# Will this change to a Trainium2 kernel pass its check?

The kernel runs 3 model parts in a row (internlm, longf, tinymoe) on the 8 cores of one Trainium2 chip. It is written with Tile and Bass and kept as a source tree under src/, which a build step joins into one file. The check builds it, runs it in the instruction-level simulator with the race detector on, and compares the outputs with a reference. The source before the change passes.

## The change

~~~diff
--- a/src/internlm/gather.py
+++ b/src/internlm/gather.py
@@ -17,21 +17,14 @@
     g, s = k.nc.gpsimd, k.s
     for arm in g.switch_core_id(n=IDS):
         signal(g, arm, 0, getattr(s, f"{name}{rank(arm)}"), s.sts)
-def spin(k):
-    g = k.nc.gpsimd
-    for _ in range(20):
-        for arm in g.switch_core_id(n=IDS):
-            for _ in range(8):
-                g.nop()
-def hear_pool(k, names):
-    g, s = k.nc.gpsimd, k.s
-    for arm in g.switch_core_id(n=IDS):
+def hear_sp(k, names):
+    sp, s = k.nc.sync, k.s
+    for arm in sp.switch_core_id(n=IDS):
         if rank(arm) == 0:
             for name in names:
                 for r in range(8):
-                    g.wait_ge(getattr(s, f"{name}{r}"), 1)
-                    g.memset(k.t.tb, 0.0).then_inc(s.mk, 1)
-                    g.wait_ge(s.mk, 8 * names.index(name) + r + 1)
+                    sp.wait_ge(getattr(s, f"{name}{r}"), 1)
+                    sp.drain()
 def sent_pool(k):
     k.nc.gpsimd.wait_ge(k.s.x1s, 8 * GROUP * (8 + 2 * 4))
 
--- a/src/internlm/plan.py
+++ b/src/internlm/plan.py
@@ -14,7 +14,7 @@
     "x": (A, (128, 5, 2048), BF), "wq": (A + 20480, (128, 16, 256), BF), "wk": (A + 28672, (128, 16, 128), BF), "wv": (A + 32768, (128, 16, 128), BF),
     "wo": (B, (128, 16, 1024), BF), "mixT": (B + 32768, (128, 8, 2, 160), BF),
 }
-LOCAL = "mk con sq tx xe acc rp ra ve kt ke sc mx ex rc nm pt te pv me oo ys nt nv zy".split()
+LOCAL = "con sq tx xe acc rp ra ve kt ke sc mx ex rc nm pt te pv me oo ys nt nv zy".split()
 REMOTE = ["x1r0", "x1r1", "y0c", "y0r"] + [f"{n}{r}" for n in ("pa", "pb", "pc") for r in range(8)]
 SENT = ["x1s", "y0cs", "y0s", "sts"]
 def load(k):
--- a/src/schedule.py
+++ b/src/schedule.py
@@ -9,11 +9,13 @@
 from src.tinymoe import plan as mplan
 def attention_sp(k):
     plan.load(k)
+    gather.hear_sp(k, ("pa", "pb"))
     lplan.load_heads(k)
     plan.load_output(k)
     lplan.load_big(k)
     lplan.load_small(k)
     mplan.load_small(k)
+    gather.hear_sp(k, ("pc",))
 def attention_pe(k):
     turn.pe(k, 0)
     turn.pe(k, 1)
@@ -125,18 +127,20 @@
     for n in range(3):
         output.dve(k, n)
 def attention_pool(k):
+    consts.pool(k)
+    k.nc.gpsimd.wait_ge(k.ring[8], 16)
     gather.tell(k, "pa")
-    gather.spin(k)
+    project.sums(k, 0, k.nc.gpsimd)
+    k.nc.gpsimd.wait_ge(k.ring[13], 16)
     gather.tell(k, "pb")
-    k.nc.gpsimd.wait_ge(k.s.sts, 2)
-    gather.hear_pool(k, ("pa", "pb"))
-    consts.pool(k)
-    project.sums(k, 0, k.nc.gpsimd)
     project.sums(k, 1, k.nc.gpsimd)
     gather.pool(k, 0)
     project.sums(k, 2, k.nc.gpsimd)
     gather.pool(k, 1)
     project.sums(k, 3, k.nc.gpsimd)
+    k.nc.gpsimd.wait_ge(k.s.acc, 5)
+    gather.tell(k, "pc")
+    k.nc.gpsimd.wait_ge(k.s.sts, 3)
     gather.pool(k, 2)
     gather.pool(k, 3)
     gather.pool(k, 4)
~~~

## Review

The change moves the rank-0 listening for pa and pb from the pool engine to the sync engine and adds pc. This first look asks what signal, tell and the rest of src/internlm/gather.py do before the change.

~~~text
$ cat -n src/internlm/gather.py | sed -n '1,80p'
1	from src.common.exchange import send, signal
2	from src.common.routes import IDS, order, rank, to_any
3	from src.internlm.config import FIRST, GROUP, OWN, tile_of
4	def pool(k, i):
5	    g, t, s = k.nc.gpsimd, k.t, k.s
6	    g.wait_ge(s.me, GROUP * (i + 1))
7	    for arm in g.switch_core_id(n=IDS):
8	        for peer in order(rank(arm)):
9	            for h in range(GROUP):
10	                to = t.mixT[:, rank(arm), h]
11	                if i == 0:
12	                    lo = 128 * h + FIRST * (tile_of(peer) - 1)
13	                    send(g, to_any(arm, peer), to[:, 0:FIRST], t.mine[:, 0, lo : lo + FIRST], s.x1r0, s.x1s)
14	                elif i == tile_of(peer):
15	                    send(g, to_any(arm, peer), to[:, FIRST:OWN], t.mine[:, i, 128 * h : 128 * h + 128], s.x1r1, s.x1s)
16	def tell(k, name):
17	    g, s = k.nc.gpsimd, k.s
18	    for arm in g.switch_core_id(n=IDS):
19	        signal(g, arm, 0, getattr(s, f"{name}{rank(arm)}"), s.sts)
20	def spin(k):
21	    g = k.nc.gpsimd
22	    for _ in range(20):
23	        for arm in g.switch_core_id(n=IDS):
24	            for _ in range(8):
25	                g.nop()
26	def hear_pool(k, names):
27	    g, s = k.nc.gpsimd, k.s
28	    for arm in g.switch_core_id(n=IDS):
29	        if rank(arm) == 0:
30	            for name in names:
31	                for r in range(8):
32	                    g.wait_ge(getattr(s, f"{name}{r}"), 1)
33	                    g.memset(k.t.tb, 0.0).then_inc(s.mk, 1)
34	                    g.wait_ge(s.mk, 8 * names.index(name) + r + 1)
35	def sent_pool(k):
36	    k.nc.gpsimd.wait_ge(k.s.x1s, 8 * GROUP * (8 + 2 * 4))
~~~

The printed lines show that tell signals rank 0 with semaphore name plus rank and increments sts locally, and hear_pool waits for each, then does a memset of tb at line 33. This look asks how plan.py places memory and semaphores and which ring entries plan.load makes.

~~~text
$ cat -n src/internlm/plan.py | sed -n '1,80p'
1	from src.common import stream
2	from src.common.arena import A, B, R1, R4
3	from src.common.routes import IDS, rank
4	from src.common.types import BF, F32
5	from src.internlm.config import BIG_O, CHUNKS, FIRST, LOAD_XO, TILES, columns_of, tile_of
6	PLACES = {
7	    "gain": (R1, (128, 16), BF), "cs": (R1 + 32, (128, 2, 5, 64), BF), "ssq": (R1 + 1312, (128, 8), F32), "rms": (R1 + 1344, (128, 8), F32),
8	    "lnv": (R1 + 1376, (128, 8), F32), "stat": (R1 + 1408, (128, 16, 4), F32), "rot": (R1 + 1664, (128, 2, 4, 3, 64), F32),
9	    "qk": (R1 + 7808, (128, 2, 3, 128), BF), "qkT": (R1 + 9344, (128, 3, 640), BF), "v": (R1 + 13184, (128, 5, 128), BF), "hT": (R1 + 14464, (128, 2, 16, 128), BF),
10	    "p": (R1 + 22656, (128, 2, 640), BF), "pn": (R1 + 25216, (128, 2, 640), BF), "pT": (R1 + 27776, (128, 2, 640), BF),
11	    "mine": (R1 + 30336, (128, 5, 256), BF), "xo": (R1 + 32896, (128, 1024), BF), "xo0": (R1 + 34944, (32, 1024), BF),
12	    "yT": (R1 + 36992, (128, 8, 128), BF), "yT0": (R1 + 39040, (128, 8, 32), BF), "yn": (R1 + 39552, (128, 1024), BF), "yn0": (R1 + 30336, (32, 1024), BF),
13	    "junk": (R4, (128, 2048), BF), "y0": (R1 + 1664, (128, 5, 2048), BF),
14	    "x": (A, (128, 5, 2048), BF), "wq": (A + 20480, (128, 16, 256), BF), "wk": (A + 28672, (128, 16, 128), BF), "wv": (A + 32768, (128, 16, 128), BF),
15	    "wo": (B, (128, 16, 1024), BF), "mixT": (B + 32768, (128, 8, 2, 160), BF),
16	}
17	LOCAL = "mk con sq tx xe acc rp ra ve kt ke sc mx ex rc nm pt te pv me oo ys nt nv zy".split()
18	REMOTE = ["x1r0", "x1r1", "y0c", "y0r"] + [f"{n}{r}" for n in ("pa", "pb", "pc") for r in range(8)]
19	SENT = ["x1s", "y0cs", "y0s", "sts"]
20	def load(k):
21	    nc, t, ins = k.nc, k.t, k.ins
22	    x = [(t.x[:, i], ins["internlm_x"][128 * i : 128 * i + 128, :]) for i in range(TILES)]
23	    by_chunk = lambda n: ins["internlm_" + n].rearrange("(p c) n -> p c n", c=CHUNKS)
24	    w = [(dst[:, 8 * h : 8 * h + 8], by_chunk(n)[:, 8 * h : 8 * h + 8]) for h in range(2) for dst, n in ((t.wq, "w_q"), (t.wk, "w_k"), (t.wv, "w_v"))]
25	    by_tile = lambda n: ins["internlm_" + n].rearrange("(i p) e -> p i e", p=128)
26	    gain = (t.gain, ins["internlm_g_a"].rearrange("(p c) -> p c", c=CHUNKS))
27	    turn = [(t.cs[:, 0], by_tile("cos")), (t.cs[:, 1], by_tile("sin"))]
28	    stream.small(nc, k.ring, 0, [*x[0:2], gain, *w, x[2], *turn, *x[3:5]])
29	    for j in range(LOAD_XO - 3, LOAD_XO + 1):
30	        nc.sync.wait_ge(k.ring[j % stream.RING], 16 * (j // stream.RING))
31	    for arm in nc.sync.switch_core_id(n=IDS):
32	        me = rank(arm)
33	        rows = [(t.xo, 128 * tile_of(me), 128), (t.xo0, FIRST * (tile_of(me) - 1), FIRST)]
34	        own = [(dst[:, to : to + n], ins["internlm_x"][r : r + m, lo : lo + n]) for dst, r, m in rows for lo, to, n in columns_of(me)]
35	        for j, (dst, src) in enumerate(own, LOAD_XO - 3):
36	            nc.sync.dma_start(dst, src).then_inc(k.ring[j % stream.RING], 16)
37	def load_output(k):
38	    nc, src = k.nc, k.ins["internlm_w_o"].rearrange("(c p) n -> p c n", p=128)
39	    for arm in nc.sync.switch_core_id(n=IDS):
40	        for j in BIG_O:
41	            (lo, to, n), (lo2, to2, n2) = columns_of(rank(arm))
42	            for a, b, m in ((lo, to, n), (lo2, to2, n2 // 2), (lo2 + n2 // 2, to2 + n2 // 2, n2 // 2)):
43	                nc.sync.dma_start(k.t.wo[:, 4 * j : 4 * j + 4, b : b + m], src[:, 4 * j : 4 * j + 4, a : a + m]).then_inc(k.big[j % stream.BIG], 16)
~~~

The printed lines of src/internlm/gather.py show the signals and waits of tell and hear_pool. This look asks in what order the engine programs in src/schedule.py run.

~~~text
$ cat -n src/schedule.py | sed -n '1,80p'
1	from src.common import consts, warm
2	from src.internlm import attend, deliver, gather, heads, norm, output, plan, project, turn
3	from src.longf import attend as lattend
4	from src.longf import finish, handover, mlp, parts, scatter
5	from src.longf import output as loutput
6	from src.longf import plan as lplan
7	from src.longf import project as lproject
8	from src.tinymoe import down, enter, experts, gates, reduce
9	from src.tinymoe import plan as mplan
10	def attention_sp(k):
11	    plan.load(k)
12	    lplan.load_heads(k)
13	    plan.load_output(k)
14	    lplan.load_big(k)
15	    lplan.load_small(k)
16	    mplan.load_small(k)
17	def attention_pe(k):
18	    turn.pe(k, 0)
19	    turn.pe(k, 1)
20	    project.pe(k, 0, 0, 16)
21	    project.pe(k, 1, 0, 8)
22	    turn.pe(k, 2)
23	    project.pe(k, 1, 8, 16)
24	    for i in range(2, 5):
25	        u = 2 * (i - 2)
26	        project.pe(k, i, 0, 3)
27	        if u:
28	            attend.mix_pe(k, u - 1)
29	        heads.pe(k, i - 2)
30	        project.pe(k, i, 3, 8)
31	        attend.scores_pe(k, u)
32	        attend.scores_pe(k, u + 1)
33	        if i < 4:
34	            turn.pe(k, i + 1)
35	        project.pe(k, i, 8, 12)
36	        if i == 4:
37	            heads.pe(k, 3)
38	        attend.turn_pe(k, u)
39	        project.pe(k, i, 12, 16)
40	        attend.mix_pe(k, u)
41	        attend.turn_pe(k, u + 1)
42	    attend.scores_pe(k, 6)
43	    attend.scores_pe(k, 7)
44	    attend.mix_pe(k, 5)
45	    heads.pe(k, 4)
46	    attend.turn_pe(k, 6)
47	    attend.scores_pe(k, 8)
48	    attend.scores_pe(k, 9)
49	    attend.mix_pe(k, 6)
50	    attend.turn_pe(k, 7)
51	    attend.mix_pe(k, 7)
52	    attend.turn_pe(k, 8)
53	    attend.turn_pe(k, 9)
54	    attend.mix_pe(k, 8)
55	    attend.mix_pe(k, 9)
56	    for n in range(3):
57	        output.pe(k, n)
58	    deliver.pe(k)
59	def attention_act(k):
60	    k.nc.scalar.preload_act_table_set("natural_log_exp_and_others")
61	    norm.act(k, 0)
62	    norm.act(k, 1)
63	    norm.act(k, 2)
64	    project.value_act(k, 0)
65	    for i in range(2, 5):
66	        u = 2 * (i - 2)
67	        heads.act(k, i - 2)
68	        project.value_act(k, i - 1)
69	        if i < 4:
70	            norm.act(k, i + 1)
71	        attend.exp_act(k, u)
72	        attend.exp_act(k, u + 1)
73	        if i == 4:
74	            heads.act(k, 3)
75	        attend.turned_act(k, u)
76	        attend.turned_act(k, u + 1)
77	    attend.exp_act(k, 6)
78	    attend.exp_act(k, 7)
79	    project.value_act(k, 4)
80	    heads.act(k, 4)
~~~

This look asks what attention_pool holds in the second part of src/schedule.py.

~~~text
$ cat -n src/schedule.py | sed -n '81,160p'
81	    attend.turned_act(k, 6)
82	    attend.turned_act(k, 7)
83	    attend.exp_act(k, 8)
84	    attend.exp_act(k, 9)
85	    attend.turned_act(k, 8)
86	    attend.turned_act(k, 9)
87	    deliver.act(k)
88	def attention_dve(k):
89	    for i in range(2):
90	        for b in range(2):
91	            turn.dve(k, i, b)
92	    project.products_dve(k, 0)
93	    turn.dve(k, 2, 0)
94	    turn.dve(k, 2, 1)
95	    for i in range(2, 5):
96	        u = 2 * (i - 2)
97	        project.products_dve(k, i - 1)
98	        if u:
99	            attend.mixed_dve(k, u - 1)
100	        attend.max_dve(k, u)
101	        attend.max_dve(k, u + 1)
102	        if i < 4:
103	            turn.dve(k, i + 1, 0)
104	        attend.weigh_dve(k, u)
105	        if i < 4:
106	            turn.dve(k, i + 1, 1)
107	        attend.weigh_dve(k, u + 1)
108	        attend.mixed_dve(k, u)
109	    project.products_dve(k, 4)
110	    project.sums(k, 4, k.nc.vector)
111	    attend.max_dve(k, 6)
112	    attend.max_dve(k, 7)
113	    attend.mixed_dve(k, 5)
114	    attend.weigh_dve(k, 6)
115	    attend.weigh_dve(k, 7)
116	    attend.mixed_dve(k, 6)
117	    attend.max_dve(k, 8)
118	    attend.max_dve(k, 9)
119	    attend.mixed_dve(k, 7)
120	    attend.weigh_dve(k, 8)
121	    attend.weigh_dve(k, 9)
122	    attend.mixed_dve(k, 8)
123	    attend.mixed_dve(k, 9)
124	    deliver.clear_dve(k)
125	    for n in range(3):
126	        output.dve(k, n)
127	def attention_pool(k):
128	    gather.tell(k, "pa")
129	    gather.spin(k)
130	    gather.tell(k, "pb")
131	    k.nc.gpsimd.wait_ge(k.s.sts, 2)
132	    gather.hear_pool(k, ("pa", "pb"))
133	    consts.pool(k)
134	    project.sums(k, 0, k.nc.gpsimd)
135	    project.sums(k, 1, k.nc.gpsimd)
136	    gather.pool(k, 0)
137	    project.sums(k, 2, k.nc.gpsimd)
138	    gather.pool(k, 1)
139	    project.sums(k, 3, k.nc.gpsimd)
140	    gather.pool(k, 2)
141	    gather.pool(k, 3)
142	    gather.pool(k, 4)
143	    deliver.credit_pool(k)
144	    handover.pool(k)
145	    gather.sent_pool(k)
146	UNITS = range(10, 16)
147	def longf_pe(k):
148	    warm.pe(k, 12, 6)
149	    for n in range(3):
150	        lproject.pe(k, n)
151	    for u in range(10, 14):
152	        lattend.scores_pe(k, u)
153	    for u in UNITS:
154	        lattend.turn_pe(k, u)
155	        if u > 10:
156	            lattend.mix_pe(k, u - 1)
157	        if u + 4 in UNITS:
158	            lattend.scores_pe(k, u + 4)
159	    lattend.mix_pe(k, 15)
160	def longf_act(k):
~~~

The printed lines of src/internlm/gather.py import send and signal from src.common.exchange. This look asks what signal emits: which engine, which bytes it writes and which semaphores it increments.

~~~text
$ cat -n src/common/exchange.py | sed -n '1,80p'
1	from src.common.routes import for_signal
2	def send(g, to, out, in_, recv, sent):
3	    pid, rid, mask = to
4	    g.remote_dma(out, in_, recv, sent, pid, rid, mask)
5	def signal(g, arm, peer, recv, sent):
6	    pid, rid, mask = for_signal(arm, peer)
7	    g.remote_sem_update(recv, sent, pid, rid, mask)
~~~

The printed lines of src/common/exchange.py show signal issuing remote_sem_update on the engine it is handed, gpsimd in tell, with no bytes written. The printed lines of src/internlm/plan.py show plan.load using stream.small over k.ring, starting at index 0, with x, gain, w and turn pieces. This look asks what src/internlm/project.py does in sums and which semaphores it waits on.

~~~text
$ cat -n src/internlm/project.py | sed -n '1,80p'
1	from src.common.stream import RING
2	from src.common.types import ACT, ALU
3	from src.internlm.config import CHUNKS, LOAD_SIN, LOAD_W
4	QKV = (("wq", 0, 256), ("wk", 256, 384), ("wv", 384, 512))
5	def pe(k, i, lo, hi):
6	    pe, t, acc = k.nc.tensor, k.t, k.bank[2 + i % 2]
7	    if lo == 0 and i >= 2:
8	        pe.wait_ge(k.s.rp, i - 1)
9	        pe.wait_ge(k.s.ve, i - 1)
10	    for c in range(lo, hi):
11	        if c % 8 == 0:
12	            pe.wait_ge(k.s.xe, 2 * i + c // 8 + 1)
13	        if c % 8 == 0 and i == 0:
14	            for j in range(LOAD_W[c // 8] - 2, LOAD_W[c // 8] + 1):
15	                pe.wait_ge(k.ring[j % RING], 16 * (j // RING + 1))
16	        for n, (w, a, b) in enumerate(QKV):
17	            last = pe.matmul(acc[:, a:b], t.hT[:, i % 2, c], getattr(t, w)[:, c], start=c == 0 and n == 0, stop=c == CHUNKS - 1, skip_group_check=True)
18	    if hi == CHUNKS:
19	        last.then_inc(k.s.acc, 1)
20	def products_dve(k, i):
21	    dve, t = k.nc.vector, k.t
22	    if i == 0:
23	        for j in (LOAD_SIN - 1, LOAD_SIN):
24	            dve.wait_ge(k.ring[j % RING], 16 * (j // RING + 1))
25	    if i >= 2:
26	        dve.wait_ge(k.s.ra, i - 1)
27	    dve.wait_ge(k.s.sq, 3 * i + 3)
28	    dve.wait_ge(k.s.acc, i + 1)
29	    heads = k.bank[2 + i % 2][:, 0:384].rearrange("t (h e) -> t h e", h=3)
30	    lo, hi = heads[:, :, 0:64], heads[:, :, 64:128]
31	    cos, sin = (t.cs[:, n, i].unsqueeze(1).to_broadcast([128, 3, 64]) for n in range(2))
32	    for n, (part, turn) in enumerate(((lo, cos), (hi, sin), (hi, cos), (lo, sin))):
33	        last = dve.scalar_tensor_tensor(t.rot[:, i % 2, n], part, t.rms[:, i : i + 1], turn, ALU.mult, ALU.mult)
34	    last.then_inc(k.s.rp, 1)
35	def sums(k, i, engine):
36	    t = k.t
37	    if i >= 2:
38	        engine.wait_ge(k.s.kt, i - 1)
39	    engine.wait_ge(k.s.rp, i + 1)
40	    rot, qk = t.rot[:, i % 2], t.qk[:, i % 2]
41	    engine.tensor_tensor(qk[:, :, 0:64], rot[:, 0], rot[:, 1], ALU.subtract)
42	    engine.tensor_tensor(qk[:, :, 64:128], rot[:, 2], rot[:, 3], ALU.add).then_inc(k.s.ra, 1)
43	def value_act(k, i):
44	    a, t = k.nc.scalar, k.t
45	    a.wait_ge(k.s.sq, 3 * i + 3)
46	    a.wait_ge(k.s.rp, i + 1)
47	    a.activation(t.v[:, i], k.bank[2 + i % 2][:, 384:512], ACT.Copy, scale=t.rms[:, i : i + 1]).then_inc(k.s.ve, 1)
~~~

The printed lines of src/internlm/plan.py show stream.small taking k.ring at line 28, and stream.RING used at lines 30 and 36; that size decides what ring[8] and ring[13] mean. This look asks how src/common/stream.py distributes loads over ring slots.

~~~text
$ cat -n src/common/stream.py | sed -n '1,60p'
1	RING, BIG, PARTS = 16, 4, 3
2	def semaphores(tc):
3	    return [tc.alloc_semaphore(f"ring{n}") for n in range(RING)], [tc.alloc_semaphore(f"big{n}") for n in range(BIG)]
4	def small(nc, ring, first, loads):
5	    for j, (dst, src) in enumerate(loads, first):
6	        if j >= RING:
7	            nc.sync.wait_ge(ring[j % RING], 16 * (j // RING))
8	        nc.sync.dma_start(dst, src).then_inc(ring[j % RING], 16)
9	def large(nc, big, first, loads):
10	    for j, (parts, credits) in enumerate(loads, first):
11	        assert len(parts) == PARTS
12	        if j >= BIG:
13	            nc.sync.wait_ge(big[j % BIG], 16 * PARTS * (j // BIG))
14	        for sem, value in credits:
15	            nc.sync.wait_ge(sem, value)
16	        for dst, src in parts:
17	            nc.sync.dma_start(dst, src).then_inc(big[j % BIG], 16)
~~~

The printed lines of src/common/stream.py place load j on ring[j % 16], and src/internlm/plan.py puts loads 0 to 13 there in order. Open hazards: blocked sync queue on rank 0, a count met by other increments, the sts wait, limits of remote_sem_update and drain. The printed lines show LOAD_W, LOAD_SIN and LOAD_XO used but not their values. This look asks which values the LOAD and BIG names carry across src.

~~~text
$ grep -rnE '^(LOAD|BIG|TILES|CHUNKS|GROUP|FIRST|OWN|R[0-9]|A,|B,|A |B )|LOAD_[A-Z]+.*=|IDS =|def for_signal|def order|def rank' src
src/tinymoe/config.py:5:CHUNKS = 12
src/tinymoe/config.py:10:LOAD_GATES, LOAD_GAIN = FIRST + BEFORE, FIRST + BEFORE + 1
src/tinymoe/plan.py:33:    stream.small(k.nc, k.ring, LOAD_GATES, [(k.t.gt, k.ins["tinymoe_gates"][:]), (k.t.gm, k.ins["tinymoe_g_m"].rearrange("(p c) -> p c", c=CHUNKS))])
src/internlm/config.py:2:TILES = 5
src/internlm/config.py:3:CHUNKS = 16
src/internlm/config.py:4:GROUP = 2
src/internlm/config.py:7:FIRST = 32
src/internlm/config.py:8:OWN = FIRST + 128
src/internlm/config.py:12:LOAD_X = (0, 1, 9, 12, 13)
src/internlm/config.py:13:LOAD_GAIN = 2
src/internlm/config.py:14:LOAD_W = (5, 8)
src/internlm/config.py:15:LOAD_SIN = 11
src/internlm/config.py:16:LOAD_XO = 17
src/internlm/config.py:17:LOADS = 18
src/internlm/config.py:18:BIG_O = (0, 1, 2, 3)
src/common/arena.py:3:R1 = CONST + 2880
src/common/arena.py:4:R2 = R1 + 43904
src/common/arena.py:5:R4 = R2 + 41504
src/common/arena.py:6:A = R4 + 10336
src/common/arena.py:8:B = A + 3 * PIECE
src/common/routes.py:4:IDS = 128
src/common/routes.py:7:def rank(arm):
src/common/routes.py:12:def order(me):
src/common/routes.py:20:def for_signal(arm, peer):
src/longf/config.py:3:CHUNKS = 6
src/longf/config.py:7:OWNERS = 2
src/longf/config.py:8:FIRST_UNIT = 10
src/longf/config.py:13:LOAD_QKV, LOAD_BQK, LOAD_BV, LOAD_BO, LOAD_VEC, LOAD_BUP, LOAD_BDOWN = (BEFORE + n for n in (2, 6, 7, 8, 16, 17, 18))
src/longf/config.py:14:LOADS = 19
src/longf/config.py:15:BIG_O, BIG_UP, BIG_DOWN, BIGS = 4, 5, 6, 7
src/build.py:155:LOADED = {}
~~~

The order of consts.pool has moved to the head of attention_pool, as the change shows. This look asks what src/common/consts.py does on the pool engine and whether it waits on anything.

~~~text
$ grep -rnE '.*' src/common/consts.py
1:from src.common.arena import CONST
2:from src.common.routes import IDS, rank
3:from src.common.types import ALU, BF, F32
4:NEG = -float(2**100)
5:PLACES = {
6:    "ident": (CONST, (128, 128), BF), "ones": (CONST + 256, (128, 128), BF), "causal": (CONST + 512, (128, 128), BF),
7:    "near": (CONST + 768, (128, 128), BF), "far": (CONST + 1024, (128, 128), BF), "zero": (CONST + 1280, (128, 128), BF),
8:    "pair": (CONST + 1536, (128, 128), F32), "pick": (CONST + 2048, (128, 64), BF), "place": (CONST + 2176, (128, 192), BF),
9:    "eps6": (CONST + 2560, (128, 1), F32), "eps5": (CONST + 2592, (128, 1), F32), "quarter": (CONST + 2624, (128, 128), BF),
10:}
11:EPS, IDENT, CAUSAL, PAIR, RANKED = 4, 7, 8, 12, 18
12:def pool(k):
13:    g, t, con = k.nc.gpsimd, k.t, k.s.con
14:    g.memset(t.ones, 1.0).then_inc(con, 1)
15:    g.memset(t.zero, 0.0).then_inc(con, 1)
16:    g.memset(t.eps6, 1e-6).then_inc(con, 1)
17:    g.memset(t.eps5, 1e-5).then_inc(con, 1)
18:    g.memset(t.pair, 0.0).then_inc(con, 1)
19:    g.memset(t.quarter, 0.25).then_inc(con, 1)
20:    g.wait_ge(con, 6)
21:    g.affine_select(t.ident, t.ones, [[-1, 128]], ALU.is_equal, 0.0, base=0, channel_multiplier=1).then_inc(con, 1)
22:    g.affine_select(t.causal, t.zero, [[-1, 128]], ALU.is_ge, NEG, base=0, channel_multiplier=1).then_inc(con, 1)
23:    g.affine_select(t.pick, t.ones[:, 0:64], [[-2, 64]], ALU.is_equal, 0.0, base=-1, channel_multiplier=1).then_inc(con, 1)
24:    for n, off in enumerate((0, 64, -64)):
25:        g.wait_ge(con, 9 + n)
26:        g.affine_select(t.pair, t.pair, [[-1, 128]], ALU.not_equal, 0.5, base=off, channel_multiplier=1).then_inc(con, 1)
27:    for arm in g.switch_core_id(n=IDS):
28:        me, way = rank(arm), 1 if rank(arm) < 4 else -1
29:        for mask, sign in ((t.near, way), (t.far, -way)):
30:            g.affine_select(mask, t.zero, [[-sign, 128]], ALU.is_ge, NEG, base=0, channel_multiplier=sign).then_inc(con, 1)
31:        for h in range(2):
32:            g.affine_select(t.place[:, 96 * h : 96 * h + 96], t.ones[:, 0:96], [[-2, 96]], ALU.is_equal, 0.0, base=64 * me - 1 - 64 * h, channel_multiplier=1).then_inc(con, 1)
33:    g.wait_ge(con, RANKED - 2)
34:    for lo, base, sign in ((0, 63, -1), (96, -64, 1)):
35:        g.affine_select(t.place[:, lo : lo + 96], t.place[:, lo : lo + 96], [[0, 96]], ALU.is_ge, 0.0, base=base, channel_multiplier=sign).then_inc(con, 1)
~~~

consts.pool waits solely on con, which its own instructions raise at lines 14 to 35. Pool now waits for acc 5 before gather.pool(2). This look asks which waits and increments heads.py holds, as heads.pe(0) to heads.pe(3) precede the fifth increment of acc.

~~~text
$ grep -rnE 'def [a-z_]+\(k|wait_ge|then_inc|if i |if b' src/internlm/heads.py
3:def turned(k, i):
4:    return k.bank16[4 if i < 3 else 1][:, 0:384].rearrange("e (h t) -> e h t", h=3)
5:def pe(k, i):
7:    if i in (1, 2):
8:        pe.wait_ge(k.s.te, 2 * i)
9:    if i == 3:
10:        pe.wait_ge(k.s.xe, 2 * TILES)
11:    if i >= 1:
12:        pe.wait_ge(k.s.ke, i)
13:    pe.wait_ge(k.s.ra, i + 1)
16:    last.then_inc(k.s.kt, 1)
17:def act(k, i):
19:    a.wait_ge(k.s.kt, i + 1)
22:    a.copy(t.qkT[:, 2, 128 * i : 128 * i + 128], rows[:, 2]).then_inc(k.s.ke, 1)
~~~

This look asks which semaphores turn.pe and turn.dve wait on before tile 0 is projected.

~~~text
$ cat -n src/internlm/turn.py | sed -n '1,30p'
1	from src.common.consts import IDENT
2	from src.common.stream import RING
3	from src.common.types import ALU
4	from src.internlm.config import CHUNKS, LOAD_GAIN, LOAD_X
5	def pe(k, i):
6	    pe, t, j = k.nc.tensor, k.t, LOAD_X[i]
7	    if i == 0:
8	        pe.wait_ge(k.s.con, IDENT)
9	    pe.wait_ge(k.ring[j % RING], 16 * (j // RING + 1))
10	    chunks = t.x[:, i].rearrange("t (p c) -> t c p", c=CHUNKS)
11	    for b in range(2):
12	        if i >= 1:
13	            pe.wait_ge(k.s.xe, 2 * (i - 1) + b + 1)
14	        for c in range(8):
15	            last = pe.transpose(k.bank16[b][:, 128 * c : 128 * c + 128], chunks[:, 8 * b + c], t.ident)
16	        last.then_inc(k.s.tx, 1)
17	def dve(k, i, b):
18	    dve, t = k.nc.vector, k.t
19	    if i == 0 and b == 0:
20	        dve.wait_ge(k.ring[LOAD_GAIN % RING], 16 * (LOAD_GAIN // RING + 1))
21	    if i >= 2:
22	        dve.wait_ge(k.s.acc, i - 1)
23	    dve.wait_ge(k.s.tx, 2 * i + b + 1)
24	    gain = t.gain[:, 8 * b : 8 * b + 8].unsqueeze(2).to_broadcast([128, 8, 128])
25	    dve.tensor_tensor(t.hT[:, i % 2, 8 * b : 8 * b + 8], k.bank16[b].rearrange("p (c t) -> p c t", c=8), gain, ALU.mult).then_inc(k.s.xe, 1)
~~~

The lines in project.py show one increment of acc. gather.pool(2) to (4) now stand behind acc 5. This look asks which lines of src wait on x1r or x1s and could need those sends earlier.

~~~text
$ grep -rnE 'x1r|x1s|x1\{|s\.y0c\b|s\.me\b|"me"|s\.con\b|s\.te\b' src
src/tinymoe/gates.py:9:    dve.wait_ge(k.s.con, IDENT)
src/tinymoe/gates.py:18:    pe.wait_ge(s.me, FIRST_UNIT + UNITS)
src/internlm/turn.py:8:        pe.wait_ge(k.s.con, IDENT)
src/internlm/norm.py:8:        a.wait_ge(k.s.con, EPS)
src/internlm/output.py:16:        pe.wait_ge(s.te, UNITS)
src/internlm/output.py:24:        pe.wait_ge(s.x1r0, EIGHT * CORES * GROUP)
src/internlm/output.py:25:        pe.wait_ge(s.x1r1, EIGHT * CORES * GROUP)
src/internlm/layer.py:90:    recv, sent = tc.alloc_semaphore("x1r", fresh=True), tc.alloc_semaphore("x1s")
src/internlm/plan.py:18:REMOTE = ["x1r0", "x1r1", "y0c", "y0r"] + [f"{n}{r}" for n in ("pa", "pb", "pc") for r in range(8)]
src/internlm/plan.py:19:SENT = ["x1s", "y0cs", "y0s", "sts"]
src/internlm/attend.py:26:    free = [(k.s.ke, TILES)] if u == 9 else [(k.s.te, u), (k.s.ke, min(u // GROUP + 1, 3))]
src/internlm/attend.py:32:    softmax.mix_pe(k, u, k.bank[7][:, 0:128], [k.t.v[:, j] for j in range(i + 1)], [(k.s.ve, i + 1), (k.s.me, u)])
src/internlm/deliver.py:13:            signal(g, arm, peer, s.y0c, s.y0cs)
src/internlm/deliver.py:23:    a.wait_ge(s.x1s, 8 * GROUP * (8 + 2 * 4))
src/internlm/deliver.py:32:    g.wait_ge(s.y0c, 1)
src/internlm/heads.py:8:        pe.wait_ge(k.s.te, 2 * i)
src/internlm/gather.py:6:    g.wait_ge(s.me, GROUP * (i + 1))
src/internlm/gather.py:13:                    send(g, to_any(arm, peer), to[:, 0:FIRST], t.mine[:, 0, lo : lo + FIRST], s.x1r0, s.x1s)
src/internlm/gather.py:15:                    send(g, to_any(arm, peer), to[:, FIRST:OWN], t.mine[:, i, 128 * h : 128 * h + 128], s.x1r1, s.x1s)
src/internlm/gather.py:36:    k.nc.gpsimd.wait_ge(k.s.x1s, 8 * GROUP * (8 + 2 * 4))
src/common/consts.py:13:    g, t, con = k.nc.gpsimd, k.t, k.s.con
src/common/softmax.py:40:    copy(k.t.pT[:, u % 2, 0:n], bank[:, 0:n]).then_inc(k.s.te, 1)
src/common/softmax.py:45:    pe.wait_ge(k.s.te, u + 1)
src/common/softmax.py:52:    copy(dst, mix).then_inc(k.s.me, 1)
src/longf/output.py:11:    pe.wait_ge(s.con, PAIR)
src/longf/mlp.py:9:    pe.wait_ge(s.te, FIRST_UNIT + UNITS)
src/longf/mlp.py:29:        pe.wait_ge(s.me, FIRST_UNIT + UNITS)
src/longf/attend.py:12:        free = [(k.s.ld, 3), (k.s.la, 3), (k.s.con, RANKED)]
src/longf/attend.py:25:    softmax.turn_pe(k, u, where(u)[2], k.bank16[4 - 2 * (u % 2)], [(k.s.te, u - 1)])
src/longf/attend.py:32:    softmax.mix_pe(k, u, mix_bank(k, u), [k.t.vv[:, j, 64 * h : 64 * h + 64] for j in range(n // 128)], [(k.s.me, max(u - 1, FIRST_UNIT))])
src/longf/scatter.py:6:    g.wait_ge(s.me, FIRST_UNIT + UNITS)
~~~

Waits on x1r0 and x1r1 stand in output.py lines 24 and 25, and on x1s in deliver.py line 23 and gather.py line 36, so none of those printed lines stands ahead of the fifth acc. Left unread are, among others, the drain on sync, norm.py, softmax.py and attend.py beyond their grep lines and remote-ring limits. Does the changed kernel pass the check?

## Verdict

1. The change moves rank 0's listening for pa and pb from pool to sync, adds pc, drops mk and the tb memset, and places the signals behind ring 8, ring 13 and acc 5.
2. Sync order: rank 0 now stops between plan.load and load_heads. pb needs loads 8 and 13 and sums(0). plan.py line 28 issues loads 0 to 13 before that stop. project.py lines 12 to 39 and turn.py lines 8 to 23 ask for those loads, con and local counts. No cycle shows.
3. pc needs acc 5. heads.py line 13 asks for ra up to 4 by then, and sums(0) to sums(3) stand ahead of the new wait on pool. The waits on x1r0 and x1r1 are in output.py lines 24 and 25, after project on PE. No cycle shows.
4. Counts: acc rises at project.py line 19, once per tile, five in total. Each pa, pb, pc name gets one signal. sts gets three and is waited for at 3. Ring 8 and ring 13 are reused only after sync waits for 16 (stream.py line 7).
5. Memory: signals carry no data. consts.pool waits only on con and now runs earlier. The memset of tb vanishes.
6. Weightiest risk: a blocked sync queue, closed by 2 and 3. Open, among others: drain on sync, remote-ring limits and norm.py; a failure there is less likely.

Forecast: passes.

## The check

~~~text
tile_stack_internlm_longf_tinymoe.py: 38 modules, 1463 lines
Relative error of output 0 in the simulator: 3.439e-03
Relative error of output 1 in the simulator: 5.620e-03
Relative error of output 2 in the simulator: 6.655e-03
1 passed
~~~

## What the pass rests on

The check passed with output errors up to 6.655e-03, which shows no cycle formed in that run. The choice under test is that plan.load stands ahead of hear_sp on sync. Does rank 0 hang in the run when the two lines in attention_sp change places?

The order of plan.load before gather.hear_sp in attention_sp guards rank 0 against waiting on itself. Its pool sends pa0 behind ring[8] >= 16, and load 8 of plan.load, on sync, raises that count. With hear_sp first, sync on rank 0 waits for pa0, its pool waits for ring[8], and the load that would release pool stands behind the wait on sync. The other cores should then stop in output.pe, which waits for rank 0's sends on x1r0.

~~~diff
--- a/src/schedule.py
+++ b/src/schedule.py
@@ -8,8 +8,8 @@
 from src.tinymoe import down, enter, experts, gates, reduce
 from src.tinymoe import plan as mplan
 def attention_sp(k):
+    gather.hear_sp(k, ("pa", "pb"))
     plan.load(k)
-    gather.hear_sp(k, ("pa", "pb"))
     lplan.load_heads(k)
     plan.load_output(k)
     lplan.load_big(k)
~~~

Deadlock in the run, likely not at the build: core 0 stuck with sync waiting for pa0 and gpsimd for ring8, the other cores likely stuck with PE waiting for x1r0.

~~~text
tile_stack_internlm_longf_tinymoe.py: 38 modules, 1463 lines
E   concourse.bass_interp.DeadlockException: Deadlock detected!
Core 2 deadlocked waiting for Sem121 (x1r0), sem=112 is_ge 128 in I-12810:  PE EventSemaphore wait:S[x1r0]>=128  layer=timed_kernel
Core 2 deadlocked waiting for Sem182 (nt), sem=0 is_ge 1 in I-13088: ACT TensorCopy wait:S[nt]>=1 out=[dt.bfloat16@timed_kernel/yn_125_set:[[1024, 128], [1, 3], [3, 128]]] in=[dt.bfloat16@banks_set+1024:[[8192, 128], [1, 384]]]  layer=timed_kernel
Core 2 deadlocked waiting for Sem226 (y0s), sem=0 is_ge 32 in I-22591:  SP EventSemaphore wait:S[y0s]>=32 wait:S[go2]>=1  layer=timed_kernel
Core 2 deadlocked waiting for Sem180 (oo), sem=0 is_ge 1 in I-13250: DVE TensorCopy wait:S[oo]>=1 out=[dt.bfloat16@timed_kernel/yT_123_set:[[1024, 128], [1, 384]]] in=[dt.float32@banks_set+32:[[4096, 128], [160, 3], [1, 128]]]  update:S[ys]++1 layer=timed_kernel
Core 2 deadlocked waiting for Sem181 (ys), sem=0 is_ge 1 in I-10591:  PL SwitchCoreId wait:S[ys]>=1 bodies=['__switch_core_id_10590_b0', '__switch_core_id_10590_b1', '__switch_core_id_10590_b2', '__switch_core_id_10590_b3', '__switch_core_id_10590_b4', '__switch_core_id_10590_b5', '__switch_core_id_10590_b6', '__switch_core_id_10590_b7', '__switch_core_id_10590_b8', '__switch_core_id_10590_b9', '__switch_core_id_10590_b10', '__switch_core_id_10590_b11', '__switch_core_id_105
(cores stuck: [0, 1, 2, 3, 4, 5, 6, 7]; every core's waits and its program are in check.log)
1 failed
~~~

## Why

In src/schedule.py, attention_sp issues plan.load before gather.hear_sp waits for pa and pb. The loads that raise ring[8] and ring[13], on which attention_pool waits before its pa and pb signals, therefore stand ahead of rank 0's wait on sync; that order passed. With those two lines exchanged, the run deadlocked with all eight cores stuck; core 2's PE showed x1r0 at 112 of 128. The printed lines do not show core 0's own waits, so the circle through pa0 and ring[8] there is inferred from the source. No run isolates the waits on acc or sts.

In these runs, the kernel passed where everything rank 0's listening engine issued for rank 0's own signals stood ahead of its wait for them, and deadlocked where loads those signals needed stood behind it.

Read before the verdict: src/internlm/gather.py:1-80, src/internlm/plan.py:1-80, src/schedule.py:1-80, src/schedule.py:81-160, src/common/exchange.py:1-80, src/internlm/project.py:1-80, src/common/stream.py:1-60, src/internlm/turn.py:1-30.
